# Will this change to a Trainium2 kernel pass its check?

The kernel runs 3 model parts in a row (t5enc, olmod, granited) on the 8 cores of one Trainium2 chip. It is written with Tile and Bass and kept as a source tree under src/, which a build step joins into one file. The check builds it, runs it in the instruction-level simulator with the race detector on, and compares the outputs with a reference. The source before the change passes.

## The change

~~~diff
--- a/src/granited/config.py
+++ b/src/granited/config.py
@@ -11,7 +11,7 @@
 LANES = {0: 8}
 PIECE = 1024
 O_BEHIND = (6, 0, 0)
-HOLDS = {12: 3, 16: 4, 35: 5, 42: 6, 53: 7, 59: 8, 75: 9, 83: 10, 95: 11, 103: 12}
+HOLDS = {16: 3, 22: 4, 39: 5, 45: 6, 57: 7, 62: 8, 79: 9, 86: 10, 98: 11, 105: 12}
 SPEC = {
     "g_m": (None, EVERY),
     "w_q": (None, None, EVERY),
--- a/src/granited/loads.py
+++ b/src/granited/loads.py
@@ -9,9 +9,6 @@
         n: L.ins[n][l].rearrange("(r q t) n -> q r (t n)", r=8, t=4 if n == "w_down" else 2)
         for n in ("w_k", "w_v", "w_q", "w_gate", "w_up", "w_down")
     }
-    if l == 0:
-        for n in ("w_k", "w_v", "w_q"):
-            rows[n] = L.ins[n][0].rearrange("(q r t) n -> q r (t n)", q=128, r=8)
     return rows
 def quarters(rows, src):
     n = rows // 4
@@ -49,9 +46,9 @@
     L.stream.run(f"granited_{l}_{upto}", loads)
 def vectors(L):
     split = "l (q t) -> q l t"
-    gain0 = L.ins["g_a"][0].rearrange("(q j) -> q j", q=128)
+    gain0 = L.ins["g_a"][0].rearrange("(r q t) -> q r t", q=128, t=2)
     moves = angle_moves(L.angles, L.ins, 32, 4)
-    moves += [(L.gain0, L.gain0[:], gain0), (L.gains, L.gains[:, 1], L.ins["g_m"].rearrange(split, t=2))]
+    moves += [(L.gain0, L.gain0[:].rearrange("q (r t) -> q r t", t=2), gain0), (L.gains, L.gains[:, 1], L.ins["g_m"].rearrange(split, t=2))]
     L.stream.vectors("granited_vectors", moves)
 def own_gains(L):
     own = L.ins["g_a"][:, bass.ds(L.kit.rank * OWN, OWN)]
--- a/src/granited/residual.py
+++ b/src/granited/residual.py
@@ -52,9 +52,17 @@
     ss, rows = L.ps.bank("ss"), L.got[kind + "_ss", l]
     row_sums(L.nc, ss[:, 0:B], L.const.ones[0:8, :], blocks(rows, 2, B))
     return ss[:, 0:B]
-def first_x(L):
-    nc, ps = L.nc, L.ps.bank("xt")
-    flip_by_matmul(nc, blocks(ps, 16, B), every(L.rows, 16), L.const.ident[0:B, 0:B])
+def open_x(L, x1t):
+    L.x0 = L.ps.bank("x0")
+    L.nc.tensor.matmul(
+        L.x0[:].rearrange("p (j b) -> p j b", b=B), L.const.ident[:], x1t[:, :, 0:B], start=True, stop=False,
+        skip_group_check=True,
+    )
+def first_x(L, rows, diag):
+    nc, ps = L.nc, L.x0
+    for j in range(16):
+        chunk = rows[0:B, j // 2, j % 2 :: 2]
+        nc.tensor.matmul(ps[:, B * j : B * j + B], chunk, diag[0:B, 0:B], start=False, stop=j == 15, skip_group_check=True)
     times(
         nc,
         L.xa0[:].rearrange("p r (t b) -> p (r t) b", b=B),
--- a/src/granited/steps.py
+++ b/src/granited/steps.py
@@ -5,6 +5,7 @@
 from src.common.matmul import idle
 from src.granited import attn, consts, loads, mlp, plan, qkv, residual
 from src.granited.config import B, OWN
+from src.olmod.rows import bf16_rows
 def take_x(L, rows):
     L.rows = rows
     own_columns(L.kit, L.x_own[:], rows, OWN)
@@ -44,7 +45,8 @@
         "vectors": lambda: loads.vectors(L),
         "own_gains": lambda: loads.own_gains(L),
         "rope": lambda: consts.rope(L),
-        "first_x": lambda: residual.first_x(L),
+        "open_x": lambda: residual.open_x(L, L.before.x1t),
+        "first_x": lambda: residual.first_x(L, bf16_rows(L.before.d_all), L.before.diag),
         "load_early": lambda: loads.until(L, 0, "q"),
         "load": lambda l: loads.until(L, l, "d3"),
         "tables": lambda: preload(L.nc, LN_EXP),
--- a/src/olmod/config.py
+++ b/src/olmod/config.py
@@ -24,7 +24,7 @@
 NEG = -(2.0**100)
 WARM_A, WARM_B, WARM_Z, WARM_X = 14, 16, 10, 2
 EARLY, SHORT, LANES, PIECE = 3, 512, 5, KIB
-GATE_UP_HOLDS, DOWN_HOLDS = {6: 1}, (2, 2, 2, 2, 2, 2)
+DOWN_HOLDS = (1, 1, 2, 2, 2, 2)
 SPEC = {
     "w_q": (None, EVERY),
     "w_k": (None, EVERY),
--- a/src/olmod/loads.py
+++ b/src/olmod/loads.py
@@ -2,7 +2,7 @@
 from src.common.layout import by_block, by_partition, by_tile
 from src.common.rope import angle_moves
 from src.common.stream import Load
-from src.olmod.config import D, DC, DOWN_HOLDS, EARLY, FL, GATE_UP_HOLDS, GU, HD, HL, LANES, NG, NJ, NL, PIECE, SHORT
+from src.olmod.config import D, DC, DOWN_HOLDS, EARLY, FL, GU, HD, HL, LANES, NG, NJ, NL, PIECE, SHORT
 from src.olmod.plan import silu_tile
 def rows(L):
     ins, b, g = L.ins, L.row_b, L.row_g
@@ -42,8 +42,7 @@
         t = L.arena.tile(f"{m}{n // 2}", [128, 2, GU, FL], BF16, L.at_gate_up[n])
         for k in range(2):
             parts += [t[:, k, j, :] for j in range(GU)]
-            hold = 0 if k else GATE_UP_HOLDS.get(n, 0)
-            loads.append(Load(t, src[2 * (n // 2) + k], t[:, k], piece=PIECE, hold=hold, lanes=LANES))
+            loads.append(Load(t, src[2 * (n // 2) + k], t[:, k], piece=PIECE, lanes=LANES))
     L.stream.run(f"olmod_gate_up{upto}", loads)
 def down(L):
     pairs, tail = by_block(L.ins["w_down"], 2), by_tile(L.ins["w_down"])
--- a/src/olmod/plan.py
+++ b/src/olmod/plan.py
@@ -67,7 +67,8 @@
     L.d_mine, L.z_mine = sent(over_masks, "d_mine", ROW, F32), sent(keys, "z_mine", D, BF16)
     L.hid = [keys(f"hid{k}", [HC], parts=B) for k in range(2)]
     L.hidt = [keys(f"hidt{k}", [FH, B]) for k in range(2)]
-    L.mixt, L.diag = keys("mixt", [HL, B]), keys("diag", [B], parts=B)
+    L.mixt = keys("mixt", [HL, B])
+    L.diag = L.arena.tile("diag", [B, B], BF16, L.arena.zones["e"][1] - ALIGN)
     L.ss_a = keys("ss_a", [1], F32, B)
     L.gains = z("gains", [2, NL], parts=B)
     L.junk = [z(f"junk{n}", [128], parts=B) for n in range(2)]
--- a/src/olmod/residual.py
+++ b/src/olmod/residual.py
@@ -40,8 +40,10 @@
         copier(nc, half)(L.x1t[:, here, :], ps[:])
 def first_residual_rows(L):
     plus(L.nc, L.x1n[:], bf16_rows(L.b_all), L.r_a[:], L.xn[:].rearrange("b (r n) -> b r n", r=N_CORES))
+def second_norm(L):
+    norm_of(L, L.ss_m[:], L.d_all, L.ss_m[:])
+    scaled(L.nc, L.diag[:], L.const.ident_f[:B, :B], L.ss_m[:])
 def second_residual(L):
-    norm_of(L, L.ss_m[:], L.d_all, L.ss_m[:])
     plus(L.nc, L.res[:].rearrange("b (r n) -> b r n", r=N_CORES), bf16_rows(L.d_all), L.ss_m[:], L.x1n[:])
     store_rows([L.nc.scalar], L.out, L.res)
 
--- a/src/olmod/steps.py
+++ b/src/olmod/steps.py
@@ -80,6 +80,7 @@
         "down": lambda: down.finish_down(L),
         "settle": lambda: settle(L),
         "sum": lambda: down.sum_partials(L),
+        "norm": lambda: residual.second_norm(L),
         "result": lambda: residual.second_residual(L),
     }
 
--- a/src/schedule.py
+++ b/src/schedule.py
@@ -38,15 +38,15 @@
 OLMOD = """
     keys:10,11 load_gate_up:5 scores:2 load_gate_up:8 t5enc.W4 t5enc.W5 values load_down
     granited.allocate mix granited.vectors granited.load_early granited.constants output
-    granited.own_gains granited.rope residual hidden down settle sum granited.keys:0,0,1,2
-    granited.idle:8 result
+    granited.own_gains granited.rope residual hidden down settle sum granited.open_x
+    granited.keys:0,0,1,2 granited.idle:6 norm
 """
 GRANITED = """
-    x load:0 tables first_x project:0 attend:0 idle:18 out:0 idle:18
+    first_x load:0 tables project:0 olmod.result x attend:0 idle:18 out:0 idle:18
     load:1 mlp:0 tables keys:1,0 idle:14 down:0 next:1 keys:1,1,2,3 idle:8 project:1 attend:1 idle:18
     out:1 idle:18
-    load:2 mlp:1 tables keys:2,0 idle:14 down:1 next:2 keys:2,1,2,3 idle:8 project:2 attend:2 idle:10
-    out:2 idle:10 mlp:2 t5enc.W3 t5enc.W4 t5enc.W5 idle:10 down:2
+    load:2 mlp:1 tables keys:2,0 idle:14 down:1 next:2 keys:2,1,2,3 idle:8 project:2 attend:2 t5enc.W3
+    t5enc.W4 t5enc.W5 idle:10 out:2 idle:10 mlp:2 idle:10 down:2
 """
 def program(kit, t5, ol, gr):
     ex, arena = kit.ex, kit.arena
@@ -58,7 +58,7 @@
     t5enc.open_layer(t5)
     ol.ss_all = plan.next_landing(t5, 2 * OLMOD_ROWS)
     ol.v_new = plan.done_rows(t5, [NEW_GROUPS, NEW_WIDTH])
-    ol.spare = plan.spare(t5)
+    ol.spare, gr.before = plan.spare(t5), ol
     run("t5enc", START)
     t5enc.late_constants(t5)
     with ex.block(plan.block(t5)):
~~~

## Review

The diff moves the first granited layer's input onto the olmod rows and a diagonal, moves the tile diag to the end of zone e, and changes load holds. How does src/olmod/plan.py place diag, d_all, b_all, x1t and the zone e tiles?

~~~text
$ cat -n src/olmod/plan.py | sed -n '1,80p'
1	from src.common.arena import Ring
2	from src.common.base import BF16, F32, KIB, N_CORES, bytes_of
3	from src.common.exchange import Block
4	from src.common.memory import ALIGN
5	from src.olmod.config import (
6	    B, D, DC, FH, FL, GP, HC, HD, HL, NG, NJ, NJ1, NL, NR, NT, PAIRS, SG,
7	)
8	from src.olmod.rows import ROW
9	W = 8 * KIB
10	GROUP = 4 * KIB
11	KT = NJ * 128 * 2
12	def allocate(L):
13	    a = L.arena
14	    L.v_dram = L.nc.dram_tensor("v_new_rows", [B, NL], BF16)
15	    first, b, c, d, e = (a.zone(z) for z in "abcde")
16	    L.at_w = first.slots(W, 3)
17	    early_rows(L, first)
18	    keys, tail = b.slots(GROUP, 6), c.slots(GROUP, 5)
19	    assert c.next == d.next, "zone d follows c"
20	    d.take(GROUP)
21	    L.at_keys, L.at_down = keys, d.slots(GROUP, 9)
22	    L.at_values = L.at_down[:7]
23	    L.at_gate_up = [*L.at_w[1:], *keys[::2], tail[0], tail[2], tail[4]]
24	    over, spare = a.zone("c"), a.zone("g")
25	    L.kt_ring = Ring(a.tile, [*over.slots(KT, 4), *spare.slots(KT, 2)])
26	    L.kt_new, L.r_qk = over("kt_new", [NG, GP, SG]), over("r_qk", [2, B], F32)
27	    results(L, e)
28	    landings(L, e)
29	    masks(L, a.zone("h", 512))
30	    softmax(L, a.zone("g"))
31	    late_tiles(L, a.zone("g"), spare, a.zone("h", 512))
32	    L.kt, L.wg, L.wu = {}, [], []
33	    L.tp, L.ps = a.banks("olmod transposes"), a.banks("olmod")
34	def early_rows(L, z):
35	    L.xn = z("xn", [D], parts=B)
36	    L.at_vn = z.next
37	    L.row_b, L.row_g = z("row_b", [6, 128], parts=1), z("row_g", [2, NL], parts=1)
38	    L.rot = z("rot", [128], F32)
39	    L.xt = z("xt", [DC, B])
40	    L.sq = z("sq", [2 * HL, B])
41	    L.ss_mine = z("ss_mine", [2 * B], F32, parts=1)
42	    L.at_qt = z.next
43	    L.qkg, L.qk_rot = z("qkg", [2 * HL, B], F32), z("qk_rot", [2 * HL, B], F32)
44	def aligned(L, z, name, shape, dtype):
45	    return L.arena.tile(name, shape, dtype, z.take(-(-bytes_of(shape[1:], dtype) // ALIGN) * ALIGN))
46	def landings(L, z):
47	    tile = lambda name, width, dtype: aligned(L, z, name, [B, N_CORES, width], dtype)
48	    L.a_all, L.b_all = tile("a_all", NL, BF16), tile("b_all", ROW, F32)
49	    L.z_all, L.d_all = tile("z_all", NL, BF16), tile("d_all", ROW, F32)
50	    every = (L.a_all, L.b_all, L.z_all, L.d_all)
51	    L.block = Block([t[:] for t in every], len(every))
52	def masks(L, z):
53	    L.mask_a = z("mask_a", [NT, GP])
54	    L.qm = z("qm", [NR, NT, 32])
55	    L.mask_b = z("mask_b", [5, GP, SG])
56	    L.perm_f, L.perm = z("perm_f", [NR, NT, GP], F32), z("perm", [NR, NT, GP])
57	    L.cols = z("cols", [6], F32)
58	    L.eps, L.r_a, L.ss_m = z("eps", [1], F32), z("r_a", [1], F32, B), z("ss_m", [1], F32, B)
59	def softmax(L, z):
60	    L.mx, L.shift, L.sums = z("mx", [5], F32), z("shift", [1], F32), z("sums", [5], F32)
61	    L.e, L.et = z("e", [NJ1 * 128]), z("et", [NJ1, PAIRS])
62	    L.den, L.rden = z("den", [1], F32), z("rden", [PAIRS], F32)
63	    assert z.next <= L.arena.zones["g"][0] + 2 * KT
64	def late_tiles(L, keys, z, over_masks):
65	    sent = lambda zone, name, width, dtype: aligned(L, zone, name, [B, width], dtype)
66	    L.a_mine, L.b_mine = sent(over_masks, "a_mine", NL, BF16), sent(over_masks, "b_mine", ROW, F32)
67	    L.d_mine, L.z_mine = sent(over_masks, "d_mine", ROW, F32), sent(keys, "z_mine", D, BF16)
68	    L.hid = [keys(f"hid{k}", [HC], parts=B) for k in range(2)]
69	    L.hidt = [keys(f"hidt{k}", [FH, B]) for k in range(2)]
70	    L.mixt, L.diag = keys("mixt", [HL, B]), keys("diag", [B], parts=B)
71	    L.ss_a = keys("ss_a", [1], F32, B)
72	    L.gains = z("gains", [2, NL], parts=B)
73	    L.junk = [z(f"junk{n}", [128], parts=B) for n in range(2)]
74	    at = z.next
75	    L.mt_all = z("mt_all", [DC, B])
76	    L.x1t = L.arena.tile("x1t", [128, DC, B], BF16, at)
77	def results(L, z):
78	    L.x1n, L.res = z("x1n", [N_CORES, NL], F32, parts=B), z("res", [D], parts=B)
79	    z.take(GROUP)
80	def silu_tile(L):
~~~

The olmod plan was seen without its residual code. What writes x1t, res and diag in the olmod residual, and in what order?

~~~text
$ cat -n src/olmod/residual.py | sed -n '1,60p'
1	from src.common.base import BF16, F32, N_CORES
2	from src.common.evacuate import copier, plus, scaled, transposed
3	from src.common.handover import store_rows
4	from src.common.layout import every, every_in_blocks, span
5	from src.common.matmul import side_by_side
6	from src.olmod.config import B, DC, GU
7	from src.olmod.rows import bf16_rows, column_halves, norm_of, rows_out
8	HALF = DC // 2
9	def output_projection(L):
10	    chunks = every(L.a_all[:].rearrange("b r n -> b (r n)"), DC)
11	    for half in range(2):
12	        here = span(half, 1, HALF)
13	        ps = L.tp.tile([128, HALF, B], BF16, "tp")
14	        bank = [ps[:, k, :] for k in range(HALF)], ps[:]
15	        transposed(L.nc, L.mt_all[:, here, :], chunks[here], L.const.ident[:B, :B], bank, half)
16	    _, ps = column_halves(L, "ps_y")
17	    side_by_side(
18	        L.nc, ps, lambda c, n: (L.mt_all[:, c, :], L.wo[:, c, 128 * n : 128 * (n + 1)]), range(DC)
19	    )
20	    rows_out(L, ps, 0, L.b_mine)
21	    L.ex.gather("b", L.b_all[:], L.b_mine[:])
22	    L.stream.payload_sent()
23	def residual_on_pe(L):
24	    L.ps_x1 = [L.ps.tile([128, HALF, B], F32, "ps_x1") for _ in range(2)]
25	    for c, chunk in enumerate(every_in_blocks(L.xn, GU)):
26	        L.nc.tensor.matmul(
27	            L.ps_x1[c // 8][:, c % 8, :], chunk, L.const.ident[:B, :B],
28	            start=c % 8 == 0, stop=False, skip_group_check=True,
29	        )
30	def first_residual(L):
31	    nc = L.nc
32	    chunks = every_in_blocks(L.a_all[:].rearrange("b r n -> b (r n)"), GU)
33	    norm_of(L, L.r_a[:], L.b_all, L.ss_a[:])
34	    nc.vector.tensor_copy(L.a_all[:], bf16_rows(L.b_all))
35	    scaled(nc, L.diag[:], L.const.ident_f[:B, :B], L.r_a[:])
36	    for half in range(2):
37	        here, ps = span(half, 1, HALF), L.ps_x1[half]
38	        for k, chunk in enumerate(chunks[here]):
39	            nc.tensor.matmul(ps[:, k, :], chunk, L.diag[:], start=False, stop=True, skip_group_check=True)
40	        copier(nc, half)(L.x1t[:, here, :], ps[:])
41	def first_residual_rows(L):
42	    plus(L.nc, L.x1n[:], bf16_rows(L.b_all), L.r_a[:], L.xn[:].rearrange("b (r n) -> b r n", r=N_CORES))
43	def second_residual(L):
44	    norm_of(L, L.ss_m[:], L.d_all, L.ss_m[:])
45	    plus(L.nc, L.res[:].rearrange("b (r n) -> b r n", r=N_CORES), bf16_rows(L.d_all), L.ss_m[:], L.x1n[:])
46	    store_rows([L.nc.scalar], L.out, L.res)
~~~

x1t is filled by copies in first_residual, from chunks taken by every_in_blocks with GU. Does the chunk order of every_in_blocks match the chunk rows[j // 2, j % 2 :: 2] in the changed first_x?

~~~text
$ cat -n src/common/layout.py | sed -n '1,70p'
1	from src.common.base import P
2	def by_partition(w):
3	    return w.rearrange("(p j) n -> p j n", p=P)
4	def by_tile(w):
5	    return w.rearrange("(k p) n -> p k n", p=P)
6	def by_block(w, n):
7	    return w.rearrange("(k p j) n -> k p j n", p=P, j=n)
8	def every_in_blocks(rows, n):
9	    size = n * P
10	    return [rows[:, at + j : at + size : n] for at in range(0, rows.shape[1], size) for j in range(n)]
11	def every(rows, n):
12	    return [rows[:, j::n] for j in range(n)]
13	def blocks(ap, n, size=P):
14	    return [ap[:, j * size : (j + 1) * size] for j in range(n)]
15	def span(i, n, size=P):
16	    return slice(i * size, (i + n) * size)
~~~

The constants D, B, GU and KiB sizes decide layouts and zone sums. What do D, NL, B, GU, HL and FH equal in src/olmod/config.py?

~~~text
$ cat -n src/olmod/config.py | sed -n '1,60p'
1	from src.common.base import EVERY, KIB
2	B = 48
3	D = 2048
4	DC = D // 128
5	HL, HD = 2, 128
6	S = 256
7	NL = HL * HD
8	FL = 1024
9	FB = FL // 128
10	FH, HC = FB // 2, FL // 2
11	GU = 2
12	PAIRED = [slice(at + f, at + 256, 2) for at in (0, 256) for f in range(2)]
13	HIDDEN = (PAIRED, [*PAIRED[:2], slice(256, 384), slice(384, 512)])
14	PAIRS = B * HL
15	GP = 8
16	NG = PAIRS // GP
17	SG = 128 // GP
18	NJ = S // SG
19	NJ1 = NJ + 1
20	EPS = 1e-06
21	SCALE = 0.088388348
22	NT = 4
23	NR = NG // NT
24	NEG = -(2.0**100)
25	WARM_A, WARM_B, WARM_Z, WARM_X = 14, 16, 10, 2
26	EARLY, SHORT, LANES, PIECE = 3, 512, 5, KIB
27	GATE_UP_HOLDS, DOWN_HOLDS = {6: 1}, (2, 2, 2, 2, 2, 2)
28	SPEC = {
29	    "w_q": (None, EVERY),
30	    "w_k": (None, EVERY),
31	    "w_v": (None, EVERY),
32	    "g_qn": (EVERY,),
33	    "g_kn": (EVERY,),
34	    "k_past": (None, EVERY, None, None),
35	    "v_past": (None, EVERY, None, None),
36	    "w_o": (None, EVERY),
37	    "g_a2": (EVERY,),
38	    "w_gate": (None, EVERY),
39	    "w_up": (None, EVERY),
40	    "w_down": (EVERY, None),
41	    "g_m2": (EVERY,),
42	}
~~~

The granited plan places its tiles over zones that the olmod tiles use. Where do xa0, the banks and other granited tiles lie?

~~~text
$ cat -n src/granited/plan.py | sed -n '1,80p'
1	from src.common.arena import Ring
2	from src.common.base import BF16, F32, KIB, P
3	from src.common.exchange import Block
4	from src.granited.config import B, D, E, KTW, LAYERS, OWN
5	SLOT = 4 * KIB
6	KT = 16 * KTW * 2
7	def allocate(L):
8	    a, b, c, d, e, f, g, h = (L.arena.zone(z) for z in "abcdefgh")
9	    slots(L, a, b, c, d, e)
10	    last = a.take(D * 2)
11	    L.kv_ring.places.append(a.take(SLOT))
12	    sending(L, a)
13	    constants(L, e)
14	    L.kt_ring = Ring(L.arena.tile, [g.take(KT), f.take(KT)])
15	    landings(L, f, last)
16	    attention(L, h, f)
17	    mlp(L, g, f)
18	    L.pk, L.ps = L.arena.banks("granited keys"), L.arena.banks("granited")
19	def slots(L, a, b, c, d, e):
20	    ring = lambda *places: Ring(L.arena.tile, places)
21	    q0, q1 = a.take(2 * SLOT), e.take(2 * SLOT)
22	    gate_up = [*b.slots(SLOT, 6), *a.slots(SLOT, 2), *c.slots(SLOT, 5), d.take(SLOT)]
23	    L.d_ring, v1 = ring(*d.slots(SLOT, 8)), a.take(2 * SLOT)
24	    L.gu_ring = ring(*gate_up, d.take(SLOT), e.take(SLOT))
25	    L.kv_ring = ring(e.take(SLOT))
26	    v0, o = e.slots(2 * SLOT, 2)
27	    e.take(512)
28	    L.k_ring = ring(*e.slots(SLOT, 2))
29	    L.q_ring, L.v_ring, L.o_ring = ring(q0, q1), ring(v0, v1), ring(o)
30	def constants(L, z):
31	    L.qpad, L.ptb = z("qpad", [4, 160]), z("ptb", [4, 128])
32	    L.vnew, L.pnew, L.knew = z("vnew", [P]), z("pnew", [P]), z("knew", [B])
33	    L.rot, L.turn = z("rot", [2, P]), z("turn", [E], F32)
34	    L.angles, L.cs = z("angles", [2, P], parts=1), z("cs", [2], F32)
35	    L.gain0 = z("gain0", [16])
36	    L.gains, L.half_gains = z("gains", [2, LAYERS, 2]), z("half_gains", [2, LAYERS, 2], F32)
37	    L.hot, L.stack = z("hot", [B]), z("stack", [B])
38	    L.stack32, L.eye = z("stack32", [B], F32), z("eye", [E], F32)
39	    L.x_own = z("x_own", [OWN], parts=B)
40	    at = z.next
41	    L.xa0, L.sq0 = z("xa_0", [8, 64]), z("sq_0", [512])
42	    L.osb = L.arena.tile("osb", [B, P, 2], BF16, at)
43	    L.eps = z("eps", [1], F32)
44	def landings(L, z, last):
45	    L.got = {}
46	    for l in range(LAYERS):
47	        for kind, shape in (("xa", [8, 64]), ("mix", [8, 64]), ("xm", [8, 64]), ("hid", [8, 128])):
48	            if kind == "xa" and l == 0:
49	                continue
50	            L.got[kind, l] = z(f"{kind}{l}", shape)
51	    for kind, l in [key for key in L.got if key[0][0] == "x"]:
52	        L.got[kind + "_ss", l] = L.arena.tile(f"{kind}{l}_ss", [8, 2 * B], BF16, z.take(256))
53	    L.got["last", 0] = L.arena.tile("in_last", [B, 8, OWN], BF16, last)
54	    L.block = Block([t[:] for t in L.got.values()], len(L.got))
55	def sending(L, z):
56	    spaced = lambda: Ring(L.arena.tile, z.slots(256, 2))
57	    L.pay_ring, L.mt_ring, L.ht_ring, L.row_ring = (spaced() for _ in range(4))
58	    L.x_ring = z.ring([64], F32)
59	def attention(L, z, small):
60	    L.p, L.part = z("p", [KTW]), z("part", [P], F32, E)
61	    L.lr, L.r = z("lr", [B], F32), z("r", [B], F32)
62	    L.kvs, L.qt = z("kvs", [P]), z("qt", [64])
63	    L.diag, L.hotp = z("diag", [P]), z("hotp", [B])
64	    L.junk_ring = z.ring([B], F32)
65	    L.st, L.st2 = small("st", [8], F32), small("st2", [8], F32)
66	def mlp(L, z, small):
67	    L.th, L.ga, L.hid = z("th", [P], F32), z("ga", [P], F32), z("hid", [P])
68	    L.gx, L.sq = z("gx", [64], F32), z("sq", [64])
69	    L.lastx = small("lastx", [64])
70	    L.stm = small("stm", [8], F32)
~~~

The changed open_x takes the x0 bank with L.ps.bank, and first_x writes into it. What do the functions in src/granited/residual.py read and write?

~~~text
$ cat -n src/granited/residual.py | sed -n '1,80p'
1	from src.common.base import ALU, BF16, F32
2	from src.common.evacuate import plus, times
3	from src.common.exchange import ONE_ROW
4	from src.common.layout import blocks, every
5	from src.common.matmul import flip_by_matmul
6	from src.common.norms import row_sums, squares, two_summands
7	from src.granited.config import B, LAYERS
8	ORDER = [(which, l) for l in range(LAYERS) for which in (1, 0)]
9	def x_tile(xa, j):
10	    return xa[:, j // 2, B * (j % 2) : B * (j % 2) + B]
11	def pick_rows(L, by_column, scale, out):
12	    junk = L.junk_ring.tile([128, B], F32, "junk")
13	    L.nc.vector.scalar_tensor_tensor(
14	        junk[:], by_column, scale, L.stack32[:], op0=ALU.mult, op1=ALU.mult, accum_out=out
15	    )
16	def gain(table, n):
17	    which, l = ORDER[n]
18	    return table[:, which, l if which else l + 1, :]
19	def next_gx(L):
20	    halves = lambda t: t[:].rearrange("q (t b) -> q t b", t=2)
21	    times(L.nc, halves(L.gx), halves(L.x), gain(L.gains, L.sent).unsqueeze(2).to_broadcast([128, 2, B]))
22	def load(L):
23	    ps = L.ps.bank("x0")
24	    flip_by_matmul(L.nc, blocks(ps, 2, B), every(L.x_own, 2), L.const.ident[0:B, 0:B])
25	    L.x, L.sent = L.x_ring.tile([128, 64], F32, "resid"), 0
26	    L.nc.vector.tensor_copy(L.x[:], ps[:, 0:64])
27	    next_gx(L)
28	def send(L, kind, l, y):
29	    nc = L.nc
30	    pay = L.pay_ring.tile([128, 64], BF16, "pay")
31	    half = gain(L.half_gains, L.sent)
32	    for t in range(2):
33	        s = slice(B * t, B * t + B)
34	        plus(nc, pay[:, s], y[:, s], half[:, t : t + 1], L.gx[:, s])
35	    L.ex.gather((kind, l), L.got[kind, l][:], pay[:])
36	    L.stream.payload_sent()
37	    x = L.x_ring.tile([128, 64], F32, "resid")
38	    plus(nc, x[:], y, 0.5, L.x[:])
39	    L.x = x
40	    L.sent += 1
41	    times(nc, L.sq[:], x[:], x[:])
42	    ps = L.ps.bank("sq")
43	    row_sums(nc, ps[0:1, 0:B], L.const.ones[:, 0:1], blocks(L.sq, 2, B))
44	    row = L.row_ring.tile([1, 2 * B], BF16, "row")
45	    two_summands(nc.vector, row[:, 0:B], row[:, B : 2 * B], ps[0:1, 0:B])
46	    L.ex.gather((kind + "_ss", l), L.got[kind + "_ss", l][:], row[:], ONE_ROW)
47	    if L.sent < len(ORDER) - 1:
48	        next_gx(L)
49	def last(L, y):
50	    plus(L.nc, L.lastx[:], y, 0.5, L.x[:])
51	def sum_squares(L, kind, l):
52	    ss, rows = L.ps.bank("ss"), L.got[kind + "_ss", l]
53	    row_sums(L.nc, ss[:, 0:B], L.const.ones[0:8, :], blocks(rows, 2, B))
54	    return ss[:, 0:B]
55	def first_x(L):
56	    nc, ps = L.nc, L.ps.bank("xt")
57	    flip_by_matmul(nc, blocks(ps, 16, B), every(L.rows, 16), L.const.ident[0:B, 0:B])
58	    times(
59	        nc,
60	        L.xa0[:].rearrange("p r (t b) -> p (r t) b", b=B),
61	        ps[:].rearrange("p (j b) -> p j b", b=B),
62	        L.gain0[:].unsqueeze(2).to_broadcast([128, 16, B]),
63	    )
64	    squares(nc, L.sq0[:], ps[:])
65	def first_sum_squares(L):
66	    ss = L.ps.bank("ss")
67	    row_sums(L.nc, ss[:, 0:B], L.const.ones[:], blocks(L.sq0, 16, B))
68	    return ss[:, 0:B]
~~~

The layouts agree: x1t chunk c and the new first_x chunk both select columns 256(c // 2) + 2q + c % 2. Zone bounds and ALIGN were not shown so far; src/olmod/plan.py imports ALIGN from src/common/memory.py. What are the zone sizes and the bank stages?

~~~text
$ cat -n src/common/memory.py | sed -n '1,60p'
1	ALIGN = 256
2	ZONES = (
3	    ("shared", 2560),
4	    ("a", 35584),
5	    ("b", 24576),
6	    ("c", 20480),
7	    ("d", 40960),
8	    ("e", 49152),
9	    ("f", 24576),
10	    ("g", 11264),
11	    ("h", 3328),
12	)
13	BANK = 2048
14	BANKS = {
15	    "t5enc start": (3, 4, 5, 6, 7, 0, 1, 2),
16	    "t5enc exps": (0, 1),
17	    "t5enc products": (2,),
18	    "t5enc attention": (3,),
19	    "t5enc scores": (4, 6),
20	    "t5enc last attention": (4, 5, 6, 7, 3),
21	    "t5enc first hidden": (0, 1, 2, 3, 4, 5, 6, 7),
22	    "t5enc ffn": (0, 1, 2),
23	    "t5enc sums": (3,),
24	    "t5enc down": (4, 5, 6, 7),
25	    "olmod transposes": (5, 6, 7),
26	    "olmod": (0, 1, 2, 3, 4),
27	    "granited keys": (5, 6, 7, 4),
28	    "granited": (0, 1, 2, 3),
29	}
~~~

Which tiles do the early loads of layer 0 fill?

~~~text
$ cat -n src/granited/loads.py | sed -n '1,70p'
1	from concourse import bass
2	from src.common.base import BF16
3	from src.common.layout import by_tile, span
4	from src.common.rope import angle_moves
5	from src.common.stream import Load
6	from src.granited.config import HOLDS, LANES, LAYERS, O_BEHIND, OWN, PIECE
7	def rows_of(L, l):
8	    rows = {
9	        n: L.ins[n][l].rearrange("(r q t) n -> q r (t n)", r=8, t=4 if n == "w_down" else 2)
10	        for n in ("w_k", "w_v", "w_q", "w_gate", "w_up", "w_down")
11	    }
12	    if l == 0:
13	        for n in ("w_k", "w_v", "w_q"):
14	            rows[n] = L.ins[n][0].rearrange("(q r t) n -> q r (t n)", q=128, r=8)
15	    return rows
16	def quarters(rows, src):
17	    n = rows // 4
18	    return [(span(i, 1, n), src[:, span(i, 1, n)]) for i in range(rows // n)]
19	def tiles(L, l):
20	    ins, rows = L.ins, rows_of(L, l)
21	    k = ins["k_past"][l].rearrange("(i b) o (h s) e -> (b h) i (o s e)", i=2, h=8)
22	    v = ins["v_past"][l].rearrange("(w c) o (h s) e -> (c h) w (o s e)", c=2, h=64)
23	    for n in range(2):
24	        yield f"k{n}", L.k_ring, (1, 2048), [(slice(0, 1), k[:, n : n + 1])]
25	    yield "kv", L.kv_ring, (2, 8, 128), [(0, rows["w_k"]), (1, rows["w_v"])]
26	    yield "q", L.q_ring, (8, 512), quarters(8, rows["w_q"])
27	    yield "v", L.v_ring, (16, 256), quarters(16, v)
28	    for n in range(8):
29	        if n == O_BEHIND[l]:
30	            yield "o", L.o_ring, (16, 256), quarters(16, by_tile(ins["w_o"][l]))
31	        sides = enumerate(("w_gate", "w_up"))
32	        yield f"gu{n}", L.gu_ring, (2, 1, 1024), [(m, rows[w][:, n : n + 1]) for m, w in sides]
33	    for n in range(4):
34	        parts = [(slice(i, i + 1), rows["w_down"][:, 2 * n + i : 2 * n + i + 1]) for i in range(2)]
35	        yield f"d{n}", L.d_ring, (2, 1024), parts
36	def begin(L):
37	    L.w, L.loads = {}, -1
38	    L.in_order = ((l, *tile) for l in range(LAYERS) for tile in tiles(L, l))
39	def until(L, l, upto):
40	    loads = []
41	    while (l, upto) not in L.w:
42	        layer, key, ring, shape, moves = next(L.in_order)
43	        t = L.w[layer, key] = ring.tile([128, *shape], BF16, "w_" + key)
44	        for where, src in moves:
45	            n = L.loads = L.loads + 1
46	            when = dict(hold=HOLDS.get(n, 0), lanes=LANES.get(n, 0))
47	            piece = None if key in ("kv", "q", "v", "o") else PIECE
48	            loads.append(Load(t, src, t[:, where], piece=piece, **when))
49	    L.stream.run(f"granited_{l}_{upto}", loads)
50	def vectors(L):
51	    split = "l (q t) -> q l t"
52	    gain0 = L.ins["g_a"][0].rearrange("(q j) -> q j", q=128)
53	    moves = angle_moves(L.angles, L.ins, 32, 4)
54	    moves += [(L.gain0, L.gain0[:], gain0), (L.gains, L.gains[:, 1], L.ins["g_m"].rearrange(split, t=2))]
55	    L.stream.vectors("granited_vectors", moves)
56	def own_gains(L):
57	    own = L.ins["g_a"][:, bass.ds(L.kit.rank * OWN, OWN)]
58	    L.stream.own(L.gains[:, 0], own.rearrange("l (q t) -> q l t", t=2))
~~~

Zone e holds o at 24576 to 32768 by src/granited/plan.py, and load:0 precedes olmod.result, which reads d_all; the end of d_all still needs ROW. diag at 48896 likely clears eps. What are ROW and norm_of?

~~~text
$ grep -rnE . src/olmod/rows.py
1:from src.common.base import AXXY, ALU, BF16, F32
2:from src.common.evacuate import times
3:from src.common.norms import by_exp, squares
4:from src.olmod.config import B, D, NL
5:ROW = NL // 2 + 2
6:def bf16_rows(rows):
7:    return rows[:].bitcast(BF16)[:, :, :NL]
8:def column_halves(L, name):
9:    tiles = [L.ps.tile([128, 128], F32, name) for _ in range(2)]
10:    return tiles, [t[64 * n : 64 * n + B, :] for n, t in enumerate(tiles)]
11:def square_half(L, mine, ps, n):
12:    return squares(L.nc, L.junk[n][:], ps[n], accum_out=mine[:, NL // 2 + n : NL // 2 + n + 1])
13:def gain_half(L, mine, ps, k, n):
14:    cols = slice(128 * n, 128 * (n + 1))
15:    return times(L.nc, mine[:].bitcast(BF16)[:, cols], ps[n], L.gains[:, k, cols])
16:def rows_out(L, ps, k, mine):
17:    for n in range(2):
18:        square_half(L, mine, ps, n)
19:        gain_half(L, mine, ps, k, 1 - n)
20:def norm_of(L, out, rows, sums):
21:    L.nc.vector.tensor_reduce(sums, rows[:, :, NL // 2 :], AXXY, ALU.add)
22:    by_exp(L.nc, out, sums, L.eps[:B], D)
~~~

ROW is 130, so d_all of zone e spans 28928 to 33088 (20480 + 4352 + 4096; 8 rows of 130 words of 4 bytes), inside the o slot up to 32768. Which pages in docs describe tiles placed by offset and the release of an earlier tile?

~~~text
$ grep -rnE 'overlap|release|offset=|deadlock' docs
(library or docs, not printed)
~~~

The docs grep pointed to docs/trainium-docs/programming-models/02-tile.md lines 29 to 54 on offsets. What happens to an access to a tile after another took its bytes?

~~~text
$ cat -n docs/trainium-docs/programming-models/02-tile.md | sed -n '26,100p'
(library or docs, not printed)
~~~

docs/trainium-docs/programming-models/02-tile.md says a placed tile's first write waits for the last use of earlier tiles there, so o would wait for result, which likely needs no late load. The x0 bank is now open from open_x to first_x, across keys. Which ring of banks do new_keys, prep_keys and project in src/granited/qkv.py take, and which loaded tiles do they read?

~~~text
$ cat -n src/granited/qkv.py | sed -n '1,75p'
1	from src.common.base import ALU, BF16
2	from src.common.evacuate import halves, scaled, transposed
3	from src.common.matmul import accumulate, side_by_side
4	from src.common.norms import by_exp
5	from src.granited.config import B, D, E, KTW, KV
6	from src.granited.residual import pick_rows, x_tile
7	def new_keys(L):
8	    L.kt = L.kt_ring.tile([128, 16, KTW], BF16, "kt")
9	def prep_keys(L, l, groups):
10	    for grp in groups:
11	        dst = L.kt[:, :, 0:KV].rearrange("p b (h s) -> p b h s", s=32)
12	        for half in range(2):
13	            ps = L.pk.tile([128, 4, 16, 8], BF16, "ktp")
14	            first = 8 * grp + 4 * half
15	            at = [(s, i) for s in range(4) for i in range(2)]
16	            outs = [ps[64 * i : 64 * i + 64, s].rearrange("p b h -> p (b h)") for s, i in at]
17	            keys = [L.w[l, f"k{i}"][:, 0, E * (first + s) : E * (first + s) + E] for s, i in at]
18	            bank = outs, ps[:].rearrange("p s b h -> p b h s")
19	            transposed(L.nc, dst[:, :, :, first : first + 4], keys, L.const.ident[:], bank, 1 - half)
20	def project(L, l, xa, sums, before_queries=None):
21	    nc, kt = L.nc, L.kt
22	    kvp, wkv = L.ps.bank("kvp"), L.w[l, "kv"]
23	    def quarter(c, n):
24	        j = 4 * c + n
25	        return x_tile(xa, j), wkv[:, :, j // 2, E * (j % 2) : E * (j % 2) + E]
26	    side_by_side(nc, [kvp[32 * n : 32 * n + 32, 0:128] for n in range(4)], quarter, range(4))
27	    by_exp(nc, L.r[:], sums(), L.eps[:], D, L.lr[:])
28	    pick_rows(L, L.r[:], 1.0, L.st[:, 5:6])
29	    scaled(nc, L.kvs[:], kvp[:, 0:128], L.st[:, 5:6])
30	    if before_queries:
31	        before_queries()
32	    qp, wq = L.ps.bank("qp"), L.w[l, "q"]
33	    for t in range(2):
34	        at = [256 * (j % 2) + 128 * t for j in range(16)]
35	        pairs = [(wq[:, j // 2, at[j] : at[j] + 128], x_tile(xa, j)) for j in range(16)]
36	        accumulate(nc, qp[:, 32 * t : 32 * t + 32], pairs)
37	    nc.vector.scalar_tensor_tensor(
38	        L.qt[:].rearrange("p (t b) -> p t b", t=2),
39	        qp[:, 0:64].rearrange("p (t b) -> p t b", t=2),
40	        E**-0.5,
41	        L.r[:].unsqueeze(1).to_broadcast([128, 2, B]),
42	        op0=ALU.mult,
43	        op1=ALU.mult,
44	    )
45	    kr, L.vn = L.ps.bank("kr"), L.ps.bank("vn")
46	    nc.tensor.matmul(kr[0:64, 0:32], L.kvs[:, 0:64], L.stack[:], start=True, stop=True)
47	    nc.scalar.copy(L.knew[0:64, :], kr[0:64, 0:32])
48	    qr = L.ps.bank("qr")
49	    qr4 = qr[:, 0:128].rearrange("p (b t d) -> p b t d", t=2, d=2)
50	    for d in range(2):
51	        out = qr4[:, :, :, d].rearrange("p b t -> p t b")
52	        nc.tensor.matmul(out, L.rot[:, d, :], L.qt[:], start=True, stop=True)
53	    nc.tensor.matmul(kr[:, 64:96], L.rot[:, 0, :], L.knew[:], start=True, stop=True)
54	    twice = L.kvs[:, 64:128].unsqueeze(1).to_broadcast([128, 2, E])
55	    nc.tensor.matmul(L.vn[0:32, 0:128], L.stack[:], twice, start=True, stop=True)
56	    halves(
57	        L.tc,
58	        lambda s, h: (
59	            L.qpad[s].rearrange("p j (i x) -> p j i x", x=40)[:, :, :, 4 * h : 4 * h + 4],
60	            qr[s, 64 * h : 64 * h + 64].rearrange("p (j i g) -> p j i g", j=4, i=4),
61	        ),
62	    )
63	    halves(L.tc, lambda s, h: (kt[s, :, KV : KV + 1], kr[s, 64 + 16 * h : 80 + 16 * h].unsqueeze(2)))
~~~

keys use the pk ring, so x0 keeps bank 0 to itself. The bodies of own_columns and settle were not shown. Does the changed kernel pass, given that the o slot lies over d_all, which result reads after load:0?

## Verdict

1. The change builds x in PSUM from x1t and diag times d_all, and moves result behind load:0 and project:0. Chunks agree: both select columns 256(j // 2) + 2q + j % 2; gain0 and layer 0 weights follow.
2. diag moves to zone e offset 48896. Granited constants end there; diag likely clears eps.
3. x0 takes bank 0; keys and idle use the pk banks 5, 6, 7, 4.
4. Greatest risk: o (zone e 24576 to 32768) covers d_all (28928 to 33088), which result reads later. Tile makes the first write wait for the last use. Of the granited weights and caches, first_x, project:0 and result need only layer 0 k, kv and q, loaded by load_early, so no cycle is seen.
5. Open: bodies of own_columns and settle, the use of shared output d_all after its block, and the moved W stores. All weigh less; rounding is likely within tolerance.

Forecast: passes.

## The check

~~~text
tile_stack_t5enc_olmod_granited.py: 50 modules, 2252 lines
Relative error of output 0 in the simulator: 4.475e-03
Relative error of output 1 in the simulator: 6.725e-03
Relative error of output 2 in the simulator: 7.564e-03
1 passed
~~~

## What the pass rests on

The check passed, so the o slot over d_all was ordered without a cycle. The other address choice is that of diag: norm writes it and first_x reads it after keys has written kt at zone g 0 to 8448. Does the kernel still build with diag back in zone g?

diag at the end of zone e lies outside kt, whose first place is zone g 0 to 8448. The old place is 7104 (z_mine 4096, hid 2048, hidt 768, mixt 192), within kt. The step keys writes kt before norm writes diag and first_x reads it. By the docs, kt's first write waits for the last use of diag, the PE matmuls of first_x, while norm's write of diag and those matmuls stand behind keys on engines in written order. Each would wait for the other: a deadlock at the build.

~~~diff
--- a/src/olmod/plan.py
+++ b/src/olmod/plan.py
@@ -68,7 +68,7 @@
     L.hid = [keys(f"hid{k}", [HC], parts=B) for k in range(2)]
     L.hidt = [keys(f"hidt{k}", [FH, B]) for k in range(2)]
     L.mixt = keys("mixt", [HL, B])
-    L.diag = L.arena.tile("diag", [B, B], BF16, L.arena.zones["e"][1] - ALIGN)
+    L.diag = keys("diag", [B], parts=B)
     L.ss_a = keys("ss_a", [1], F32, B)
     L.gains = z("gains", [2, NL], parts=B)
     L.junk = [z(f"junk{n}", [128], parts=B) for n in range(2)]
~~~

Likely a deadlock at the build: the scheduler should report instructions waiting for tile slots, with the first write of kt behind the release of diag. The simulator should never start.

~~~text
tile_stack_t5enc_olmod_granited.py: 50 modules, 2252 lines
E   concourse.bass_interp.DeadlockException: Deadlock detected!
E   Tile w_o_5697 (needed by I-8047, InstRemoteWaitInc from src/common/stream.py:26) is waiting for a slot of tag 'offset=148736 bytes=8192 bufs=1 align_bytes=256' of pool 'sbuf' (bufs=1); live tiles on the bytes of that tag's free slots: d_all_1958.
E   Tile kt_5598 (needed by I-5608, InstTensorCopy from src/common/evacuate.py:19) is waiting for a slot of tag 'offset=197888 bytes=8448 bufs=1 align_bytes=256' of pool 'sbuf' (bufs=1); live tiles on the bytes of that tag's free slots: diag_1984.
E   Tile ktp_5639 (needed by I-5640, InstMatmult from src/common/matmul.py:18) is waiting for a slot of tag 'offset=12288 bytes=2048 bufs=1 align_bytes=32' of pool 'psum' (bufs=1); all of that tag's slots are held by ktp_5599.
E   If the tiles on a line above must be live at the same time, raise bufs= for their tag or give some of them another tag.
E   If tiles on the same bytes must be live at the same time, give one of them other bytes, for example with offset= or a larger ring window.
Core 0 deadlocked waiting for tile slot w_o_5697 (space=SB, bytes=1048576, tag=Some("offset=148736 bytes=8192 bufs=1 align_bytes=256_sbuf_95")) in I-8047
Core 0 deadlocked waiting for tile slot kt_5598 (space=SB, bytes=1081344, tag=Some("offset=197888 bytes=8448 bufs=1 align_bytes=256_sbuf_95")) in I-5608
Core 0 deadlocked waiting for tile slot kt_5598 (space=SB, bytes=1081344, tag=Some("offset=197888 bytes=8448 bufs=1 align_bytes=256_sbuf_95")) in I-5618
Core 0 deadlocked waiting for tile slot ktp_5639 (space=PSUM, bytes=262144, tag=Some("offset=12288 bytes=2048 bufs=1 align_bytes=32_psum_98")) in I-5640
(cores stuck: [0]; every core's waits and its program are in check.log)
1 failed
~~~

## Why

In src/olmod/plan.py the changed kernel places diag in the last 256 bytes of zone e, clear of the first place of kt, zone g 0 to 8448. In src/schedule.py granited.keys writes kt before norm writes diag and first_x reads it. With diag back in zone g the build deadlocked: kt waited for bytes held by the live diag, and a ktp matmul of keys waited for a bank held by an earlier ktp. w_o was waiting on d_all too. The passing run ordered w_o over d_all; no run isolates that overlap, the holds or the x0 bank. To carry away: diag on kt's bytes held while its uses all stood before granited.keys, as before the change, and failed once norm and first_x used it afterwards; in zone e the later uses held.

Read before the verdict: src/olmod/plan.py:1-80, src/olmod/residual.py:1-60, src/common/layout.py:1-70, src/olmod/config.py:1-60, src/granited/plan.py:1-80, src/granited/residual.py:1-80, src/common/memory.py:1-60, src/granited/loads.py:1-70, docs/trainium-docs/programming-models/02-tile.md:26-100, src/granited/qkv.py:1-75.
